# Will this change to a Trainium2 kernel pass its check?

The kernel runs 4 model parts in a row (lintf, samvit, mingru, tinystar) on the 8 cores of one Trainium2 chip. It is written with Tile and Bass and kept as a source tree under src/, which a build step joins into one file. The check builds it, runs it in the instruction-level simulator with the race detector on, and compares the outputs with a reference. The source before the change passes.

## The change

~~~diff
--- a/src/mingru/windows.py
+++ b/src/mingru/windows.py
@@ -8,11 +8,11 @@
     t, ident = p.t, p.t("ident")
     p.pool.tensor_tensor(t("m.fold"), ident[:, 0:64], ident[:, 64:128], ALU.add)
     p.pool.tensor_copy(t("m.order")[:, 0 : C.CRIT], ident[:N, C.REST : C.ROWS])
-    p.pool.tensor_copy(t("m.order")[:, C.CRIT : C.ROWS], ident[:N, 0 : C.REST])
-def stage(p, halves):
+    return p.pool.tensor_copy(t("m.order")[:, C.CRIT : C.ROWS], ident[:N, 0 : C.REST])
+def stage(p, folds, halves):
     t, fold, src = p.t, p.t("m.fold"), p.t("s.halves")
     low, twin, high = p.bank[0], p.bank[1], p.bank[2]
-    a = chain(p, low.ap[:N, :], [(fold, src[:, 0:512])], [halves, low.free])
+    a = chain(p, low.ap[:N, :], [(fold, src[:, 0:512])], [folds, halves, low.free])
     b = chain(p, twin.ap[:N, :], [(fold, src[:, 0:512])], twin.free)
     c = chain(p, high.ap[:N, 0:256], [(fold, src[:, 512:768])], high.free)
     y = p.dve.after(a).tensor_copy(t("m.y1")[:, 0:512], low.ap[:N, :])
@@ -20,7 +20,7 @@
     s = p.act.after(b).activation(t("m.junk"), twin.ap[:N, :], FN.Square, accum_out=total)
     s = p.dve.after(s).tensor_scalar(root, total, 1.0 / C.WIDTH, C.EPS, ALU.mult, ALU.add)
     s = p.pool.after(s).tensor_tensor(root, root, t("half")[:N, :], ALU.pow)
-    xn = p.dve.after(y, s).scalar_tensor_tensor(t("m.xn"), t("m.y1")[:, 0:512], root, t("m.ga"), ALU.mult, ALU.mult)
+    xn = p.dve.after(y, s, p.stream.mark("m.vec")).scalar_tensor_tensor(t("m.xn"), t("m.y1")[:, 0:512], root, t("m.ga"), ALU.mult, ALU.mult)
     c = p.act.after(c).copy(t("m.y1")[:, 512:768], high.ap[:N, 0:256])
     (m,) = turn(p, t("m.xn"), (3,), (FOUR,), xn)
     turned = bf16(p.bank[3])[:, 0 : 4 * N].rearrange("p (k r) -> p k r", k=4)
--- a/src/samvit/mlp.py
+++ b/src/samvit/mlp.py
@@ -36,6 +36,7 @@
         p.bank[bank].free = m
         marks.append(m)
     xh = p.act.after(xn).activation(t("s.xh"), row, FN.Copy, scale=0.5)
+    p.bank[2 * RESIDUAL].free = p.bank[2 * RESIDUAL + 1].free = xh
     return marks, xh
 def stage(p, heads):
     t = p.t
@@ -49,6 +50,6 @@
         steps = [bias_row(p, t("s.half"), C.ROW_DOWN, C.COLS[c], 128)]
         steps += [(t("s.hid")[:, j, :], t("s.down")[:, j, C.COLS[c]], hid[j], p.stream.mark(f"s.down{j // 6}")) for j in range(12)]
         m = chain(p, out, steps, p.bank[4 + c].free)
-        m = p.dve.after(m, xh).tensor_tensor(t("s.part")[:, C.COLS[c]], out, t("s.xh")[:, C.COLS[c]], ALU.add)
+        m = p.bank[4 + c].free = p.dve.after(m, xh).tensor_tensor(t("s.part")[:, C.COLS[c]], out, t("s.xh")[:, C.COLS[c]], ALU.add)
     return m
 
--- a/src/schedule.py
+++ b/src/schedule.py
@@ -36,7 +36,7 @@
 def ahead(p):
     ready = m_scan.ahead(p)
     t_query.ahead(p)
-    p.dve.tensor_scalar(p.t("t.eighth"), p.t("t.rows")[0:2, :], 0.125, None, ALU.mult)
+    p.dve.after(p.stream.mark("t.vec")).tensor_scalar(p.t("t.eighth"), p.t("t.rows")[0:2, :], 0.125, None, ALU.mult)
     return ready
 def run(tc, ins, outs):
     with ExitStack() as stack, tc.manual_schedule():
@@ -58,11 +58,11 @@
             warm.spin(p, 0, 10)
             rows = exchange.swap(p, "rows", t("l.pair")[:, 0, :], t("l.pair")[:, 1, :], y)
             p.stream.through("s.far", after=rows.here)
-        with p.section("samvit"):
+        with p.section("samvit_mingru_tinystar"):
             s_attend.ahead(p)
             s_attend.prepare(p)
             qk, v = s_attend.stage(p, side)
-            m_windows.prepare(p)
+            folds = m_windows.prepare(p)
             mT = s_scores.stage(p, qk, v)
             heads = exchange.swap(p, "heads", t("s.other"), t("s.mT").rearrange("p j r -> p (j r)"), mT)
             p.stream.through("s.down1", after=heads.here)
@@ -71,9 +71,8 @@
             exchange.to_first(p, "y0", [(p.gathered["y0"], t("l.pair")[:, 1, :])], None)
             halves = exchange.scatter(p, "halves", t("s.halves"), t("s.part"), part, "R (m S j) c -> S (R m j) c", m=4, j=4)
             p.stream.through("m.gate", after=halves.here)
-        with p.section("mingru_tinystar"):
             p.act.engine.preload_act_table(FN.Silu)
-            piece, y1 = m_windows.stage(p, None)
+            piece, y1 = m_windows.stage(p, folds, halves.there)
             pieces = exchange.gather(p, "pieces", t("m.pieces"), t("m.piece").rearrange("p k r -> p (k r)"), piece)
             p.stream.through("m.wo", after=pieces.here)
             ready = ahead(p)
--- a/src/tinystar/keys.py
+++ b/src/tinystar/keys.py
@@ -5,12 +5,12 @@
         bank = p.bank[banks[n % len(banks)]]
         dst = bf16(bank)[:, 0:384]
         for i in range(3):
-            lane = p.pe.after(ready, bank.free)
+            lane = p.pe.after(ready, p.stream.mark("t.kn"), bank.free)
             src = t("t.kn")[:, b, 2 * i : 2 * i + 2, :].rearrange("p j e -> p (j e)")
             m = (lane if i == 2 else lane.quiet).transpose(dst[:, i * 128 : i * 128 + 128], src, t("ident"))
         out = t("t.kT")[:, b, :, :].rearrange("p i n -> p (i n)")
         bank.free = p.dve.after(m).tensor_copy(out, dst) if n % 2 else p.act.after(m).copy(out, dst)
 def double(p):
     t = p.t
-    return p.dve.tensor_copy(t("t.kn")[64:128, :, 5, :], t("t.kn")[0:64, :, 5, :])
+    return p.dve.after(p.stream.mark("t.kn")).tensor_copy(t("t.kn")[64:128, :, 5, :], t("t.kn")[0:64, :, 5, :])
 
~~~

## Review

The change merges the section samvit with mingru_tinystar and adds explicit waits where the section boundary likely ordered things. src/schedule.py: what runs in each section?

~~~text
$ cat -n src/schedule.py | sed -n '1,80p'
1	from contextlib import ExitStack
2	from src.common import consts, exchange, outputs, slots, warm
3	from src.common.isa import ALU, FN
4	from src.common.program import Program
5	from src.lintf import attend as l_attend
6	from src.lintf import loads as l_loads
7	from src.lintf import mix as l_mix
8	from src.lintf import mlp as l_mlp
9	from src.lintf import plan as l_plan
10	from src.mingru import loads as m_loads
11	from src.mingru import mlp as m_mlp
12	from src.mingru import plan as m_plan
13	from src.mingru import scan as m_scan
14	from src.mingru import windows as m_windows
15	from src.samvit import attend as s_attend
16	from src.samvit import loads as s_loads
17	from src.samvit import mlp as s_mlp
18	from src.samvit import plan as s_plan
19	from src.samvit import scores as s_scores
20	from src.tinystar import attend as t_attend
21	from src.tinystar import keys as t_keys
22	from src.tinystar import loads as t_loads
23	from src.tinystar import mlp as t_mlp
24	from src.tinystar import plan as t_plan
25	from src.tinystar import query as t_query
26	from src.tinystar import total as t_total
27	PLAN = [*consts.PLAN, *slots.PLAN, *l_plan.PLAN, *s_plan.PLAN, *m_plan.PLAN, *t_plan.PLAN]
28	def fill(p, core):
29	    first, second = s_loads.batches(p, core)
30	    m_own, m_late = m_loads.batches(p)
31	    vec, kn, vn, t_first, t_late = t_loads.batches(p, core)
32	    small, gates, wo = m_own[:1], m_own[1:4], m_own[4:]
33	    gate, up, down = m_late
34	    for batches in (first, second, gates, [kn], small, [vec], [gate, up], wo, [down], t_first, [vn], t_late):
35	        p.stream.add(batches)
36	def ahead(p):
37	    ready = m_scan.ahead(p)
38	    t_query.ahead(p)
39	    p.dve.tensor_scalar(p.t("t.eighth"), p.t("t.rows")[0:2, :], 0.125, None, ALU.mult)
40	    return ready
41	def run(tc, ins, outs):
42	    with ExitStack() as stack, tc.manual_schedule():
43	        p = Program(tc, ins, outs, PLAN, stack)
44	        t, nc = p.t, p.nc
45	        p.stream.add(l_loads.batches(p))
46	        side = nc.vector.snap(nc.vector.partition_id() // 4)
47	        p.gathered = slots.gathered(p)
48	        with p.section("lintf"):
49	            p.stream.through("l.rows2")
50	            core = nc.sync.partition_id()
51	            fill(p, core)
52	            consts.make(p)
53	            nc.gpsimd.remote_dma_hostgen_rebase()
54	            k, mine = l_attend.stage(p)
55	            states = exchange.gather(p, "states", t("l.states"), t("l.mine").rearrange("p j f -> p (j f)"), mine)
56	            p.stream.through("s.rows", after=states.here)
57	            y = l_mlp.stage(p, l_mix.stage(p, k, states))
58	            warm.spin(p, 0, 10)
59	            rows = exchange.swap(p, "rows", t("l.pair")[:, 0, :], t("l.pair")[:, 1, :], y)
60	            p.stream.through("s.far", after=rows.here)
61	        with p.section("samvit"):
62	            s_attend.ahead(p)
63	            s_attend.prepare(p)
64	            qk, v = s_attend.stage(p, side)
65	            m_windows.prepare(p)
66	            mT = s_scores.stage(p, qk, v)
67	            heads = exchange.swap(p, "heads", t("s.other"), t("s.mT").rearrange("p j r -> p (j r)"), mT)
68	            p.stream.through("s.down1", after=heads.here)
69	            s_mlp.early(p, mT)
70	            part = s_mlp.stage(p, heads)
71	            exchange.to_first(p, "y0", [(p.gathered["y0"], t("l.pair")[:, 1, :])], None)
72	            halves = exchange.scatter(p, "halves", t("s.halves"), t("s.part"), part, "R (m S j) c -> S (R m j) c", m=4, j=4)
73	            p.stream.through("m.gate", after=halves.here)
74	        with p.section("mingru_tinystar"):
75	            p.act.engine.preload_act_table(FN.Silu)
76	            piece, y1 = m_windows.stage(p, None)
77	            pieces = exchange.gather(p, "pieces", t("m.pieces"), t("m.piece").rearrange("p k r -> p (k r)"), piece)
78	            p.stream.through("m.wo", after=pieces.here)
79	            ready = ahead(p)
80	            t_keys.turn(p, range(0, 12), (4, 5, 6, 7), t_keys.double(p))
~~~

The sections run lintf, samvit, mingru_tinystar; the boundary to be removed stands at line 74, but these lines do not show what it means. src/common/program.py: which bank frees does section() set?

~~~text
$ cat -n src/common/program.py | sed -n '1,80p'
1	from contextlib import contextmanager
2	from src.common.arena import Arena
3	from src.common.lanes import EPOCH, Lane
4	from src.common.stream import Stream
5	class Bank:
6	    def __init__(self, ap):
7	        self.ap, self.free = ap, None
8	class Program:
9	    def __init__(self, tc, ins, outs, plan, stack):
10	        self.tc, self.nc = tc, tc.nc
11	        nc = tc.nc
12	        self.ins = {k: v[tuple(slice(None) for _ in v.shape)] for k, v in ins.items()}
13	        self.outs = [v[:, :] for v in outs]
14	        engines = dict(pe=nc.tensor, act=nc.scalar, dve=nc.vector, pool=nc.gpsimd)
15	        self.lanes = {k: Lane(k, e, tc.alloc_semaphore("lane_" + k)) for k, e in engines.items()}
16	        self.pe, self.act, self.dve, self.pool = (self.lanes[k] for k in engines)
17	        self.arena = Arena(tc, plan, stack)
18	        self.pairs = self.arena.pairs
19	        self.bank = [Bank(self.pairs[i // 2][:, i % 2, :]) for i in range(8)]
20	        self.stream = Stream(self)
21	        self.entered = False
22	    def t(self, name):
23	        return self.arena.ap(name)
24	    @contextmanager
25	    def section(self, name):
26	        done = {}
27	        EPOCH[0] += 1
28	        with self.tc.tile_critical(name=name, done=done):
29	            for lane in self.lanes.values():
30	                lane.begin()
31	            for bank in self.bank:
32	                bank.free = None
33	            self.stream.begin()
34	            self.foreign = []
35	            yield
36	            self.stream.finish(done)
37	            for sem, count, ap in self.foreign:
38	                done.setdefault((sem, count), []).append(whole(ap))
39	            for lane in self.lanes.values():
40	                assert lane.covered, f"{name}: the last instructions of {lane.name} raise nothing"
41	                if lane.count:
42	                    done.setdefault((lane.sem, lane.count), []).extend(whole(a) for a in lane.touched.values())
43	def whole(ap):
44	    t = ap.tensor
45	    return t[tuple(slice(None) for _ in t.shape)]
~~~

program.py lines 25 to 42 show that a section calls begin() on each lane, resets bank.free to None and begins the stream. The samvit side of the banks is expected in src/samvit/mlp.py. Which banks does it write, and which frees does it leave behind?

~~~text
$ cat -n src/samvit/mlp.py | sed -n '1,60p'
1	from src.common.gelu import up_gelu
2	from src.common.isa import ALU, FN
3	from src.common.mm import bias_row, chain
4	from src.common.norm import centred_halves, statistics
5	from src.common.turn import bf16, scaled, turn
6	from src.common.vectors import SIX
7	from src.common.warm import spin
8	from src.samvit import config as C
9	RESIDUAL, PARTIAL = 1, 2
10	def halves(p, pair):
11	    return [p.pairs[pair][:, 0, :], p.pairs[pair][:, 1, 0:256]]
12	def early(p, mT):
13	    t, x = p.t, p.t("s.x").rearrange("p a f -> p (a f)")
14	    for c, out in enumerate(halves(p, RESIDUAL)):
15	        cols = C.COLS[c]
16	        steps = [(t("ident"), x[:, C.CHUNKS[c]]), bias_row(p, t("s.rows"), C.ROW_O, cols, 128)]
17	        steps += [(t("s.mT")[:, k, :], t("s.own")[:, k, cols], mT) for k in range(3)]
18	        chain(p, out, steps, [p.bank[2].free, p.bank[3].free], part="first")
19	def projected(p, heads):
20	    t = p.t
21	    other = t("s.other").rearrange("p (k r) -> p k r", k=3)
22	    for c, out in enumerate(halves(p, RESIDUAL)):
23	        x1 = chain(p, out, [(other[:, k, :], t("s.far")[:, k, C.COLS[c]]) for k in range(3)], [heads.there, p.stream.mark("s.far")], part="next")
24	    return x1
25	def norm(p, x1):
26	    t, cols = p.t, p.t("s.cols")
27	    row = p.pairs[RESIDUAL][:, :, :].rearrange("p a f -> p (a f)")[:, 0:768]
28	    root = statistics(p, row, C.COLS, t("stat"), t("mean"), t("root")[:, 0:1], C.EPS, x1)
29	    xn = centred_halves(p, t("s.xn"), p.pairs[RESIDUAL][:, :, :], t("mean"), t("root")[:, 0:1], t("root")[:, 1:2], root)
30	    turned = turn(p, t("s.xn"), (6, 0), (SIX[4:6], SIX[0:4]), xn)
31	    marks = []
32	    for lane, bank, m0, tiles in ((p.dve, 0, turned[1], range(0, 4)), (p.act, 6, turned[0], range(4, 6))):
33	        for n, k in enumerate(tiles):
34	            m = scaled(p, lane, t("s.h2T")[:, k, :], bf16(p.bank[bank])[:, n * 128 : n * 128 + 128],
35	                       C.column(cols, C.TILES_M, k, C.GAIN_M), C.column(cols, C.TILES_M, k, C.BIAS_M), m0)
36	        p.bank[bank].free = m
37	        marks.append(m)
38	    xh = p.act.after(xn).activation(t("s.xh"), row, FN.Copy, scale=0.5)
39	    return marks, xh
40	def stage(p, heads):
41	    t = p.t
42	    p.act.engine.preload_act_table(FN.Gelu_apprx_tanh)
43	    x1 = projected(p, heads)
44	    spin(p, 4, 6)
45	    h2, xh = norm(p, x1)
46	    p.stream.through("t.vec", after=h2[0])
47	    hid = up_gelu(p, t("s.hid"), t("s.h2T"), t("s.up"), t("s.cols"), C.BIAS_UP, (0, 1, 6, 7), h2, [p.stream.mark("s.up0", "s.up1", "s.up2")] * 3)
48	    for c, out in enumerate(halves(p, PARTIAL)):
49	        steps = [bias_row(p, t("s.half"), C.ROW_DOWN, C.COLS[c], 128)]
50	        steps += [(t("s.hid")[:, j, :], t("s.down")[:, j, C.COLS[c]], hid[j], p.stream.mark(f"s.down{j // 6}")) for j in range(12)]
51	        m = chain(p, out, steps, p.bank[4 + c].free)
52	        m = p.dve.after(m, xh).tensor_tensor(t("s.part")[:, C.COLS[c]], out, t("s.xh")[:, C.COLS[c]], ALU.add)
53	    return m
~~~

samvit/mlp.py shows banks 2 and 3 as residual, 4 and 5 as partial. src/common/lanes.py: how are counts and waits held across a section?

~~~text
$ cat -n src/common/lanes.py | sed -n '1,80p'
1	EPOCH = [0]
2	class Mark:
3	    def __init__(self, sem, count):
4	        self.sem, self.count, self.epoch = sem, count, EPOCH[0]
5	class Quiet:
6	    def __init__(self, lane):
7	        self.lane = lane
8	    def __getattr__(self, op):
9	        return lambda *args, **how: self.lane.issue(op, False, args, how)
10	class Lane:
11	    def __init__(self, name, engine, sem):
12	        self.name, self.engine, self.sem = name, engine, sem
13	        self.quiet = Quiet(self)
14	        self.begin()
15	    def begin(self):
16	        self.count, self.covered, self.seen, self.touched = 0, True, {}, {}
17	    def after(self, *marks):
18	        for m in marks:
19	            if isinstance(m, (list, tuple)):
20	                self.after(*m)
21	            elif m is not None and m.epoch == EPOCH[0] and self.seen.get(id(m.sem), 0) < m.count:
22	                self.engine.wait_ge(m.sem, m.count)
23	                self.seen[id(m.sem)] = m.count
24	        return self
25	    def issue(self, op, marked, args, how):
26	        for a in (*args, *how.values()):
27	            tensor = getattr(a, "tensor", None)
28	            if tensor is not None and tensor.name not in self.touched:
29	                self.touched[tensor.name] = a
30	        inst = getattr(self.engine, op)(*args, **how)
31	        self.covered = marked
32	        if not marked:
33	            return None
34	        inst.then_inc(self.sem, 1)
35	        self.count += 1
36	        return Mark(self.sem, self.count)
37	    def __getattr__(self, op):
38	        return lambda *args, **how: self.issue(op, True, args, how)
~~~

lanes.py line 21 drops a None mark or a mark of another epoch. The stream object was begun per section in program.py line 33, with its body unread. src/common/stream.py: what do mark, through, begin and finish do, and which marks become None at a section start?

~~~text
$ cat -n src/common/stream.py | sed -n '1,80p'
1	from src.common.isa import F32
2	from src.common.lanes import Mark
3	RING = 32
4	IN_FLIGHT = 4_000_000
5	LARGE = 60_000
6	class Batch:
7	    def __init__(self, name, loads, queue="sync"):
8	        self.name, self.loads, self.queue = name, loads, queue
9	class Stream:
10	    def __init__(self, program):
11	        self.nc = program.nc
12	        self.ring = [program.tc.alloc_semaphore(f"load{i}") for i in range(RING)]
13	        self.order, self.issued = [], 0
14	        self.begin()
15	    def begin(self):
16	        self.count, self.live, self.done, self.flying = [0] * RING, {}, [], []
17	    def add(self, batches):
18	        self.order += batches
19	    def through(self, name, after=None):
20	        self.hold(after)
21	        while True:
22	            batch = self.order.pop(0)
23	            self.issue(batch)
24	            if batch.name == name:
25	                return
26	    def hold(self, mark):
27	        if mark is not None:
28	            self.nc.sync.wait_ge(mark.sem, mark.count)
29	    def issue(self, batch):
30	        large = size_of(batch.loads[0][0]) >= LARGE
31	        groups = [[load] for load in batch.loads] if large else [batch.loads]
32	        self.live[batch.name] = [self.load(group, getattr(self.nc, batch.queue)) for group in groups]
33	    def load(self, loads, engine):
34	        slot = self.issued % RING
35	        self.issued += 1
36	        if self.count[slot]:
37	            engine.wait_ge(self.ring[slot], self.count[slot])
38	        self.count[slot] += 16 * len(loads)
39	        mark = Mark(self.ring[slot], self.count[slot])
40	        if engine is self.nc.sync:
41	            self.make_room(sum(size_of(dst) for dst, _ in loads), mark)
42	        for dst, src in loads:
43	            engine.dma_start(out=dst, in_=src).then_inc(self.ring[slot], 16)
44	        self.done += [(mark, dst) for dst, _ in loads]
45	        return mark
46	    def make_room(self, size, mark):
47	        while self.flying and sum(n for n, _ in self.flying) + size > IN_FLIGHT:
48	            _, oldest = self.flying.pop(0)
49	            self.nc.sync.wait_ge(oldest.sem, oldest.count)
50	        self.flying.append((size, mark))
51	    def mark(self, *names):
52	        return [self.live.get(n) for n in names]
53	    def finish(self, done):
54	        for mark, ap in self.done:
55	            t = ap.tensor
56	            done.setdefault((mark.sem, mark.count), []).append(t[tuple(slice(None) for _ in t.shape)])
57	def size_of(ap):
58	    n = 4 if ap.dtype == F32 else 2
59	    for k in ap.shape:
60	        n *= k
61	    return n
~~~

stream.py line 52 gives None for a batch not yet issued. The hazards include unmarked loads, unfreed banks and received halves. The load batches taken in schedule.py lines 29 to 31 come from s_loads, m_loads and t_loads, whose bodies are unread. src/mingru/loads.py: which batch names and destinations does it give?

~~~text
$ cat -n src/mingru/loads.py | sed -n '1,60p'
1	from src.common.stream import Batch
2	from src.common.vectors import pieces, tall_loads, tiled
3	from src.mingru import config as C
4	def batches(p):
5	    i, t = (lambda n: p.ins["mingru_" + n]), p.t
6	    plain = lambda name, src: Batch("m." + name, pieces(t("m." + name), i(src).rearrange("(k p) n -> p k n", p=128), 0, i(src).shape[0] // 128, 4))
7	    split = lambda name, src: Batch("m." + name, pieces(t("m." + name), tiled(i(src)), 0, 4, 1))
8	    w = lambda name, src: Batch("m." + name, [(t("m." + name), tiled(i(src)))])
9	    row = lambda n: i(n).rearrange("(a n) -> a n", a=1)
10	    small = Batch("m.vec", tall_loads([i("b_u"), i("b_f")], t("m.vec")) + [
11	        (t("m.rows"), row("b_o")),
12	        (t("m.ga"), row("g_a").to_broadcast([C.OWN, C.WIDTH])),
13	        (t("m.gm"), row("g_m").to_broadcast([C.ROWS, C.WIDTH])),
14	    ])
15	    own = [small, w("wf", "w_f"), w("wu", "w_u"), w("wy", "w_y"), plain("wo", "w_o")]
16	    return own, [split("gate", "w_mgate"), split("up", "w_mup"), plain("down", "w_mdown")]
~~~

The m.vec, t.vec and t.kn marks that the change adds depend on load batches that are issued before. src/tinystar/loads.py: which batches exist, under which names and into which tiles?

~~~text
$ cat -n src/tinystar/loads.py | sed -n '1,60p'
1	import numpy as np
2	from concourse import bass
3	from src.common.stream import Batch
4	from src.common.vectors import tall_loads, tiled, wide_loads
5	from src.tinystar import config as C
6	def cache(p, core, name, tile):
7	    src = p.ins[f"tinystar_{name}_past"].rearrange("(m s j) o n e -> m s j (o n) e", m=3, s=8)
8	    loads = []
9	    for m in range(3):
10	        mine = src[m, bass.ds(core, 1), :, :, :].rearrange("s j n e -> (s j) n e")
11	        rows = slice(4 * m, 4 * m + 4)
12	        for part, first, deep in ((tile[0:64, rows, :, :], 0, 6), (tile[64:128, rows, 0:5, :], 384, 5)):
13	            keys = mine[:, first : first + 64 * deep, :].rearrange("j (p t) e -> p j t e", t=deep)
14	            loads.append((part, keys))
15	    return loads
16	def selection():
17	    out = np.zeros((8, 12, 96), np.float32)
18	    for r in range(8):
19	        for i in range(12):
20	            out[r, i, 32 * (i // 4) + 4 * r + i % 4] = 1
21	    return out
22	def batches(p, core):
23	    i, t = (lambda n: p.ins["tinystar_" + n]), p.t
24	    split = lambda tile, src: list(zip((tile[:, 0:4], tile[:, 4:6]), tiled(i(src), joined=True)))
25	    plain = lambda name, src: Batch("t." + name, [(t("t." + name), i(src).rearrange("(k p) n -> p k n", p=128))])
26	    row = lambda n: i(n).rearrange("(a n) -> a n", a=1)
27	    table = p.nc.inline_tensor(selection(), name="row_selection")
28	    own = [
29	        Batch("t.vec", wide_loads([i(n) for n in C.WIDE], t("t.wide")) + tall_loads([i(n) for n in C.TALL], t("t.tall")) + wide_loads([i("b_up")], t("t.bias")) + [
30	            (t("t.rows")[0:1, :], row("b_o")),
31	            (t("t.rows")[1:2, :], row("b_down")),
32	            (t("t.rows")[2:3, 0:64], row("b_k")),
33	            (t("t.rows")[2:3, 64:128], row("b_k")),
34	            (t("t.rows")[3:4, 0:64], row("b_v")),
35	            (t("t.pick"), table[bass.ds(core, 1), :, :].rearrange("a i n -> (a i) n")),
36	        ]),
37	        Batch("t.kn", cache(p, core, "k", t("t.kn"))),
38	        Batch("t.vn", cache(p, core, "v", t("t.vn"))),
39	    ]
40	    first = [Batch("t.wq", split(t("t.wq"), "w_q")), Batch("t.wk", split(t("t.wk")[:, :, 0, :], "w_k")), Batch("t.wv", split(t("t.wv"), "w_v"))]
41	    return *own, first, [plain("wo", "w_o"), Batch("t.up", [(t("t.up"), tiled(i("w_up")))]), Batch("t.down", [(t("t.down"), tiled(i("w_down")))])]
~~~

The diff adds marks to windows.stage; the old one relied on the boundary for its inputs. src/mingru/windows.py: which tiles, banks and constants does it touch without a mark?

~~~text
$ cat -n src/mingru/windows.py | sed -n '1,50p'
1	from src.common.isa import ALU, FN
2	from src.common.mm import chain
3	from src.common.turn import bf16, turn
4	from src.common.vectors import FOUR
5	from src.mingru import config as C
6	N = C.OWN
7	def prepare(p):
8	    t, ident = p.t, p.t("ident")
9	    p.pool.tensor_tensor(t("m.fold"), ident[:, 0:64], ident[:, 64:128], ALU.add)
10	    p.pool.tensor_copy(t("m.order")[:, 0 : C.CRIT], ident[:N, C.REST : C.ROWS])
11	    p.pool.tensor_copy(t("m.order")[:, C.CRIT : C.ROWS], ident[:N, 0 : C.REST])
12	def stage(p, halves):
13	    t, fold, src = p.t, p.t("m.fold"), p.t("s.halves")
14	    low, twin, high = p.bank[0], p.bank[1], p.bank[2]
15	    a = chain(p, low.ap[:N, :], [(fold, src[:, 0:512])], [halves, low.free])
16	    b = chain(p, twin.ap[:N, :], [(fold, src[:, 0:512])], twin.free)
17	    c = chain(p, high.ap[:N, 0:256], [(fold, src[:, 512:768])], high.free)
18	    y = p.dve.after(a).tensor_copy(t("m.y1")[:, 0:512], low.ap[:N, :])
19	    total, root = t("m.total")[:, 0:1], t("m.total")[:, 1:2]
20	    s = p.act.after(b).activation(t("m.junk"), twin.ap[:N, :], FN.Square, accum_out=total)
21	    s = p.dve.after(s).tensor_scalar(root, total, 1.0 / C.WIDTH, C.EPS, ALU.mult, ALU.add)
22	    s = p.pool.after(s).tensor_tensor(root, root, t("half")[:N, :], ALU.pow)
23	    xn = p.dve.after(y, s).scalar_tensor_tensor(t("m.xn"), t("m.y1")[:, 0:512], root, t("m.ga"), ALU.mult, ALU.mult)
24	    c = p.act.after(c).copy(t("m.y1")[:, 512:768], high.ap[:N, 0:256])
25	    (m,) = turn(p, t("m.xn"), (3,), (FOUR,), xn)
26	    turned = bf16(p.bank[3])[:, 0 : 4 * N].rearrange("p (k r) -> p k r", k=4)
27	    piece = p.dve.after(m).tensor_copy(t("m.piece"), turned[:, :, 0 : C.SENT])
28	    low.free, twin.free, high.free, p.bank[3].free = y, s, c, piece
29	    return piece, c
~~~

windows uses banks 0 to 3. samvit/mlp.py line 47 gives banks 0, 1, 6 and 7 to up_gelu, which likely sets or drops their frees. src/common/gelu.py: which engine reads each bank last, and does bank.free carry that mark?

~~~text
$ cat -n src/common/gelu.py | sed -n '1,40p'
1	from src.common.isa import FN
2	from src.common.vectors import hidden
3	PER_BANK = 4
4	def up_gelu(p, hid, xT, w, cols, bias, ring, ready, landed, per_bank=PER_BANK, plain=False):
5	    tiles, rows, deep = hid.shape[1], hid.shape[2], xT.shape[1]
6	    units = [slice(j * 128, j * 128 + 128) for j in range(tiles)] if plain else hidden(tiles)
7	    column = lambda j: bias + (j if plain else 2 * j)
8	    marks = []
9	    for g in range(0, tiles, per_bank):
10	        bank = p.bank[ring[(g // per_bank) % len(ring)]]
11	        mine = range(g, min(g + per_bank, tiles))
12	        for j in mine:
13	            for k in range(deep):
14	                lane = p.pe.after(ready, landed[g // per_bank], bank.free)
15	                last = j == mine[-1] and k == deep - 1
16	                m = (lane if last else lane.quiet).matmul(bank.ap[:, (j - g) * rows : (j - g + 1) * rows], w[:, k, units[j]], xT[:, k, :], start=k == 0, stop=k == deep - 1)
17	        for j in mine:
18	            marks.append(p.act.after(m).activation(hid[:, j, :], bank.ap[:, (j - g) * rows : (j - g + 1) * rows], FN.Gelu_apprx_tanh, bias=cols[:, column(j) : column(j) + 1]))
19	        bank.free = marks[-1]
20	    return marks
~~~

gelu.py line 19 frees banks 0, 1 and 6 on act marks. The change rests on the batches that samvit issues: s.down1, t.vec and the order first, second, gates, kn, m.vec. src/samvit/loads.py: which names do first and second hold?

~~~text
$ cat -n src/samvit/loads.py | sed -n '1,60p'
1	from concourse import bass
2	from src.common.stream import Batch
3	from src.common.vectors import pieces, tall_loads, tiled, wide_loads
4	from src.samvit import config as C
5	def batches(p, core):
6	    i, t = (lambda n: p.ins["samvit_" + n]), p.t
7	    w = lambda name, src: Batch("s." + name, list(zip((t("s." + name)[:, 0:4, :], t("s." + name)[:, 4:6, :]), tiled(i(src), joined=True))))
8	    half = core // 4
9	    halves = i("w_o").rearrange("(a k p) n -> a p k n", a=2, p=128)
10	    pick = lambda a: halves[bass.ds(a, 1), :, :, :].rearrange("a p k n -> (a p) k n")
11	    up, down = tiled(i("w_up")), tiled(i("w_down"))
12	    first = [
13	        Batch("s.vec", wide_loads([i(n) for n in C.WIDE], t("s.wide")) + tall_loads([i(n) for n in C.TALL], t("s.tall")) + wide_loads([i("b_up")], t("s.bias"))),
14	        Batch("s.rows", wide_loads([i(n) for n in C.ROWS], t("s.rows"))),
15	        Batch("s.hank", [(t("s.hank"), bass.AP(i("pos_bias").tensor, 384, [[1, 128], [1023, 6], [1, 128]]))]),
16	        w("wq", "w_q"),
17	        w("wk", "w_k"),
18	        w("wv", "w_v"),
19	        Batch("s.own", [(t("s.own"), pick(half))]),
20	        Batch("s.far", [(t("s.far"), pick(1 - half))]),
21	        *[Batch(f"s.up{c}", pieces(t("s.up"), up, 2 * c, 2 * c + 2, 1)) for c in range(3)],
22	    ]
23	    return first, [
24	        *[Batch(f"s.down{c}", pieces(t("s.down"), down, 6 * c, 6 * c + 6, 2)) for c in range(2)],
25	    ]
~~~

src/samvit/loads.py ends with s.down1. windows.stage passes halves, low.free and folds to chain, and its second and third chains pass the bank free alone. src/common/mm.py: does chain make the PE wait for its ready argument before the first product, and which instruction carries the mark?

~~~text
$ cat -n src/common/mm.py | sed -n '1,50p'
1	def chain(p, out, steps, ready=None, part=None):
2	    for i, (a, b, *marks) in enumerate(steps):
3	        last = i == len(steps) - 1
4	        lane = p.pe.after(ready, marks)
5	        m = (lane if last else lane.quiet).matmul(out, a, b, start=part != "next" and i == 0, stop=last, skip_group_check=part is not None)
6	    return m
7	def rows_by(xT, w, cols):
8	    return [(xT[:, k, :], w[:, k, cols]) for k in range(xT.shape[1])]
9	def cols_by(xT, w, cols):
10	    return [(w[:, k, cols], xT[:, k, :]) for k in range(xT.shape[1])]
11	def bias_row(p, stack, i, cols, rows):
12	    n = i + 1
13	    return (p.t("ident")[:n, i : i + 1].to_broadcast([n, rows]), stack[:n, cols])
14	def bias_col(p, stack, i, cols, rows):
15	    n = i + 1
16	    return (stack[:n, cols], p.t("ident")[:n, i : i + 1].to_broadcast([n, rows]))
~~~

chain waits before its first product. The order of norm's banks depends on who reads them last. src/common/norm.py: which engines read banks 2 and 3, and does its last mark cover each of them?

~~~text
$ cat -n src/common/norm.py | sed -n '1,70p'
1	from src.common.isa import ALU, FN
2	def statistics(p, x, chunks, stat, mean, root, eps, ready):
3	    dve, rows = p.dve, x.shape[0]
4	    for i, c in enumerate(chunks):
5	        part = x[(slice(None), *c)] if isinstance(c, tuple) else x[:, c]
6	        m = dve.after(ready).bn_stats(stat[:rows, i, :], part)
7	    m = dve.after(m).bn_aggr(mean[:rows, :], stat[:rows, : len(chunks), :])
8	    m = dve.after(m).tensor_scalar(root[:rows, :], mean[:rows, 1:2], eps, None, ALU.add)
9	    return p.pool.after(m).tensor_tensor(root[:rows, :], root[:rows, :], p.t("half")[:rows, :], ALU.pow)
10	def centred(p, out, x, mean, root, mark):
11	    rows = x.shape[0]
12	    return p.dve.after(mark).tensor_scalar(out, x, mean[:rows, 0:1], root[:rows, :], ALU.subtract, ALU.mult)
13	def centred_halves(p, out, pair, mean, root, shift, mark):
14	    rows = out.shape[0]
15	    low = p.dve.after(mark).tensor_scalar(out[:, 0:512], pair[:, 0, :], mean[:rows, 0:1], root[:rows, :], ALU.subtract, ALU.mult)
16	    m = p.act.after(mark).activation(shift[:rows, :], mean[:rows, 0:1], FN.Identity, scale=root[:rows, :])
17	    m = p.act.after(m).activation(shift[:rows, :], shift[:rows, :], FN.Identity, scale=-1.0)
18	    high = p.act.after(m).activation(out[:, 512:768], pair[:, 1, 0:256], FN.Identity, bias=shift[:rows, :], scale=root[:rows, :])
19	    return [low, high]
20	def mean_square(p, x, junk, total, root, eps, ready):
21	    rows, n = x.shape[0], x.shape[1]
22	    m = p.act.after(ready).activation(junk, x, FN.Square, accum_out=total[:rows, :])
23	    m = p.dve.after(m).tensor_scalar(root[:rows, :], total[:rows, :], 1.0 / n, eps, ALU.mult, ALU.add)
24	    return p.pool.after(m).tensor_tensor(root[:rows, :], root[:rows, :], p.t("half")[:rows, :], ALU.pow)
~~~

norm's list holds low and high, so xh covers banks 2 and 3. The merged loads pass the 32 slots: up to m.up they use 31, so m.wo starts reuse.

## Verdict

1. The change joins samvit with mingru_tinystar. The section boundary at line 74 of schedule.py goes; the change sets marks and bank frees in its place.
2. Loads: stream.py line 52 gives live marks. The change adds m.vec and t.vec on DVE, t.kn on PE and DVE.
3. Banks: gelu.py line 19 frees 0, 1, 6. Banks 2 and 3 get xh, which follows both halves of norm; 4 and 5 get the DVE mark.
4. Fold and halves: folds and halves.there stand before the first chain of windows.
5. Weightiest: ring reuse from m.wo on. stream.py line 37 waits for the old count.
6. Left open: the library's treatment of repeated ring keys in done, likely harmless. Outcome: passes.

Forecast: passes.

## The check

~~~text
tile_stack_lintf_samvit_mingru_tinystar.py: 46 modules, 1581 lines
Relative error of output 0 in the simulator: 2.730e-03
Relative error of output 1 in the simulator: 4.127e-03
Relative error of output 2 in the simulator: 5.169e-03
Relative error of output 3 in the simulator: 6.181e-03
1 passed
~~~

## What the pass rests on

The check passed with relative errors up to 6.181e-03, so the added marks and frees sufficed in this run. The wait on halves.there is taken as the one that bears most, since windows.stage had None before, with a section boundary between the scatter and its reads. Does the kernel fail when just that wait goes?

halves.there makes the PE wait in windows.stage until all parts of s.halves have arrived from the cores. Without it, folds and low.free remain before the first chain; both concern earlier work. The PE would go from the down products straight to the fold matmuls, while DVE still adds the residual and the scatter has not been delivered. The first matmul should then read s.halves before any core's data has been written, so the check that bytes were last written through the tensor should stop the run.

~~~diff
--- a/src/schedule.py
+++ b/src/schedule.py
@@ -72,7 +72,7 @@
             halves = exchange.scatter(p, "halves", t("s.halves"), t("s.part"), part, "R (m S j) c -> S (R m j) c", m=4, j=4)
             p.stream.through("m.gate", after=halves.here)
             p.act.engine.preload_act_table(FN.Silu)
-            piece, y1 = m_windows.stage(p, folds, halves.there)
+            piece, y1 = m_windows.stage(p, folds, None)
             pieces = exchange.gather(p, "pieces", t("m.pieces"), t("m.piece").rearrange("p k r -> p (k r)"), piece)
             p.stream.through("m.wo", after=pieces.here)
             ready = ahead(p)
~~~

The build should succeed. The simulator should stop with a bad read: an uninitialized read of s.halves by a PE matmul of the first chain in windows.stage, likely before the race detector reports the missing order.

~~~text
tile_stack_lintf_samvit_mingru_tinystar.py: 46 modules, 1581 lines
E   concourse.bass_interp.WorkerFailure: Worker process crashed during simulation: 1 (exit code 1), 3 (exit code 1), 4 (exit code 1), 6 (exit code 1), 7 (exit code 1), 8 (exit code 1)
E   Worker 1 raised RuntimeError: Attempt to read data for sbuf tensor timed_kernel/s.halves_2302 (id: 97) accessed memory that's uninitialized [len(self.mem_ids) = 144]
E   caused by RuntimeError: in instruction I-2315: OpDebugInfo(OpDebugInfoData { op_name: None, tensorizer_id: None, filename: Some("tile_stack_lintf_samvit_mingru_tinystar.py"), lineno: Some(94), bass_funcname: Some("common_lanes__Lane.issue"), kernel_name: Some("test_tile_stack_lintf_samvit_mingru_tinystar:timed_kernel"), 
E   (The other workers' errors are in this exception's `raised`, and on stderr.)
1 failed
~~~

## Why

The first chain in src/mingru/windows.py reads s.halves, which the scatter in src/schedule.py fills. Before the change the scatter stood in section samvit and m_windows.stage, called with None, in the next section. The change puts both into one section and passes halves.there; chain in src/common/mm.py hands it to p.pe.after, which issues a wait_ge in src/common/lanes.py, so the PE waits before the first product. That kernel passed; with None in place of halves.there and nothing else changed, worker 1 stopped on an uninitialized read of s.halves. The runs do not isolate the other additions: folds, the bank frees and the marks m.vec, t.vec and t.kn. In this kernel, reading s.halves held with the scatter in the section before, or in the same section behind halves.there, and failed in the same section without that wait.

Read before the verdict: src/schedule.py:1-80, src/common/program.py:1-80, src/samvit/mlp.py:1-60, src/common/lanes.py:1-80, src/common/stream.py:1-80, src/mingru/loads.py:1-60, src/tinystar/loads.py:1-60, src/mingru/windows.py:1-50, src/common/gelu.py:1-40, src/samvit/loads.py:1-60, src/common/mm.py:1-50, src/common/norm.py:1-70.
